# Will this change to a Trainium2 kernel pass its check?

The kernel runs 3 model parts in a row (internvit, dcn, santa) on the 8 cores of one Trainium2 chip. It is written with Tile and Bass and kept as a source tree under src/, which a build step joins into one file. The check builds it, runs it in the instruction-level simulator with the race detector on, and compares the outputs with a reference. The source before the change passes.

## The change

~~~diff
--- a/src/dcn/finish.py
+++ b/src/dcn/finish.py
@@ -61,6 +61,6 @@
         f.finish(out[3], d.y1, pp[0], pp[3], d.gn, d.bb, k.c.eps5, *(getattr(d, n + h) for n in ("xp", "stall", "mv", "rs") for h in "AB"))
         f.finish(z, d.h2allA, d.h2allB, k.stream.slot("d23"))
         turn_rows(k, f, d, m, s.y0a)
-        warm(k, pp[0][:, 0, :], 30)
+        warm(k, pp[0][:, 0, :], 8)
         f.end(pp[0], k.c.ones, lanes=("pe",))
 
--- a/src/internvit/enter.py
+++ b/src/internvit/enter.py
@@ -9,17 +9,16 @@
     with k.flows.section("vit_attention") as f:
         xs_loads(k, f, v)
         k.stream.issue(f, "su0")
-        norm = Norm1(k, f, v, [pp[i][:, j, :].bitcast(BF16).rearrange("p (k q) -> p k q", k=8) for i in (0, 3) for j in range(2)])
+        norm = Norm1(k, f, v, [pp[i][:].rearrange("p b (k q) -> p (b k) q", k=4) for i in (0, 3)])
         proj = Project(k, f, v)
         vbank = [pp[2][:, i, :].rearrange("p (b c) -> p b c", b=4) for i in range(2)]
         col = k.early.turn(f, None, pp[1][:, 0, :].bitcast(BF16))
         proj.scale_weights(col)
         proj.constants(pp[1][:, 1, :], col)
-        warm(k, pp[2][:, 1, :], 24)
+        warm(k, pp[2][:, 1, :], 12)
         for b in range(8):
             norm.scale(b)
             norm.turn(b)
-            warm(k, pp[2][:, 1, :], 6)
             if b == 4:
                 xa = [norm.out[i] for i in range(4)]
                 f.pe.wait(proj.const, col)
@@ -31,7 +30,7 @@
         proj.spread(1, 1, pp[1][:, 0, :], proj.heads(1, 1, pp[1][:, 0, :], xb))
         turned = k.late.turn(f, norm.out[7], pp[3][:, 1, :].bitcast(BF16))
         ready = [m for marks in proj.done.values() for m in marks]
-        att.max_unit(f, 0, 0, [*ready, norm.out[5]])
+        att.max_unit(f, 0, 0, [*ready, norm.out[6]])
         proj.values(0, vbank[0], xa, 0)
         proj.values(0, vbank[0], xa, 1)
         att.max_unit(f, 0, 1, [turned])
--- a/src/internvit/ln1.py
+++ b/src/internvit/ln1.py
@@ -1,7 +1,7 @@
 import concourse.bass as bass
 from src.internvit import config as cfg
 from src.common.types import ACT, ALU, LOG_EXP, P
-DVE_COPIES = (2, 4, 6)
+DVE_COPIES = (3, 5)
 def statistics(k, v):
     nc, ins, c = k.nc, k.ins, k.c
     with k.flows.section("vit_statistics") as f:
@@ -56,7 +56,7 @@
         bank = self.banks[b % n]
         f.pe.wait(self.scaled[b], self.out.get(b - n))
         for j in range(cfg.KB):
-            ins = nc.tensor.transpose(bank[:, j, :], v.xn[:, b % 3, j * P : (j + 1) * P], k.c.ident[:])
+            ins = nc.tensor.matmul(bank[:, j, :], v.xn[:, b % 3, j * P : (j + 1) * P], k.c.ident[:], start=True, stop=True)
         self.turned[b] = f.pe.tick(ins)
         lane, copy = (f.dve, nc.vector.tensor_copy) if b in DVE_COPIES else (f.act, nc.scalar.copy)
         lane.wait(self.turned[b])
--- a/src/schedule.py
+++ b/src/schedule.py
@@ -26,7 +26,7 @@
     more += [(s, over("rows2", splan.ROWS_Y1, 8, 2)), (s, over("rows3", splan.ROWS_Y2, 10))]
     for layer, tensors in more:
         vars(layer).update(vars(tensors))
-    d.shared = {n + h: k.nc.dram_tensor(f"all_{n}{h}", [8, P, 512], BF16, addr_space="Shared") for n in ("x1", "h1") for h in "AB"}
+    d.shared = {n + h: k.nc.dram_tensor(f"all_{n}{h}", [8, P, 512], BF16, addr_space="Shared") for n, h in (("h1", "A"), ("x1", "B"), ("h1", "B"))}
     k.early = Pack(k, vit.EARLY, v.pk0, v.cols0, v.cols0b)
     k.late = Pack(k, vit.LATE, v.pk1, v.cols1, v.cols1b)
     k.tail = Pack(k, dcn.COLUMNS + santa.COLUMNS, d.pk2, d.cols2)
@@ -46,7 +46,7 @@
         rows(o[0:P, :].rearrange("p (r c) -> p r c", r=8), s.every2[:])
         rows(o[P:192, :].rearrange("p (r c) -> p r c", r=8), s.every3[0:64])
 def arrivals(v, m, d, s):
-    return [v.mrall, v.gotA, v.gotB, *(getattr(m, n + h) for n in "hg" for h in "AB"), d.yT, *d.shared.values(), d.stallA, d.stallB, d.h2allA, d.h2allB, s.st3all, s.yall, s.every0, s.every1, s.got0, s.got1, s.every2, s.every3]
+    return [v.mrall, v.gotA, v.gotB, *(getattr(m, n + h) for n in "hg" for h in "AB"), d.yT, d.x1allA, *d.shared.values(), d.stallA, d.stallB, d.h2allA, d.h2allB, s.st3all, s.yall, s.every0, s.every1, s.got0, s.got1, s.every2, s.every3]
 def pair(line, out, mine):
     line.landed(line.to_sibling(out, mine), out)
 def run(k):
@@ -68,12 +68,11 @@
         line.landed(line.gather(d.yT[:], m.y0A[:], "R p k j -> S p R k j"), d.yT[:])
         vmlp.second_down(k, m)
         pair(line, m.gB[:], m.sB[:])
+        cross0.run(k, d)
+        line.landed(line.gather(d.x1allA[:], d.x1hA[:], "R p m c -> S p R m c"), d.x1allA[:])
+        for n, src, t in (("h1A", d.h1A, d.h1allA), ("x1B", d.x1hB, d.x1allB), ("h1B", d.h1B, d.h1allB)):
+            line.gather_shared(d.shared[n], t[:].rearrange("p r m c -> p r (m c)"), src[:].rearrange("p m c -> p (m c)"))
         vmlp.total(k, m)
-        cross0.run(k, d)
-        for h in "AB":
-            for n in ("x1", "h1"):
-                t, src = getattr(d, f"{n}all{h}"), getattr(d, ("x1h" if n == "x1" else n) + h)
-                line.gather_shared(d.shared[n + h], t[:].rearrange("p r m c -> p r (m c)"), src[:].rearrange("p m c -> p (m c)"))
         cross1.run(k, d)
         for h in "AB":
             for n, pattern in (("stall", "R p b c -> S p R b c"), ("h2all", "R p c -> S p R c")):
~~~

## Review

The diff changes the banks handed to Norm1, the transpose into a matmul, DVE_COPIES and a warm call inside the loop. This look opens src/internvit/ln1.py, named by the hunk, to ask what Norm1 waits on before each bank is written and copied.

~~~text
$ cat -n src/internvit/ln1.py | sed -n '1,75p'
1	import concourse.bass as bass
2	from src.internvit import config as cfg
3	from src.common.types import ACT, ALU, LOG_EXP, P
4	DVE_COPIES = (2, 4, 6)
5	def statistics(k, v):
6	    nc, ins, c = k.nc, k.ins, k.c
7	    with k.flows.section("vit_statistics") as f:
8	        xl = f.load(f.sp, k.sems.own[0], v.xl[:], ins[cfg.N + "x"][bass.ds(k.spid * P, P), :])
9	        nc.scalar.preload_act_table_set(LOG_EXP)
10	        k.early.load(f, f.act, k.sems.early)
11	        e = f.load(f.act, k.sems.early, v.vrow[0:1, :], ins[cfg.N + "b_v"].rearrange("(o c) -> o c", o=1))
12	        f.finish(e, v.pk0, v.vrow)
13	        for b, n in enumerate("qkv"):
14	            f.finish(f.load(f.sp, k.sems.w[b], v.wraw[:, b], ins[cfg.N + "w_" + n].rearrange("(k p) c -> p k c", p=P)), v.wraw)
15	        for i in range(2):
16	            own = f.load(f.sp, k.sems.own[1], v.xo[64 * i : 64 * i + 64, :], ins[cfg.N + "x"][bass.ds(k.spid * cfg.OWN + cfg.HALF * i, cfg.OWN), :])
17	        f.finish(own, v.xo)
18	        f.finish(k.late.load(f, f.act, k.sems.late), v.pk1)
19	        f.dve.wait(xl)
20	        for i in range(2):
21	            m = f.dve.tick(nc.vector.bn_stats(v.st6[:, i, :], v.xl[:, 512 * i : 512 * i + 512]))
22	        f.dve.wait(m)
23	        m = f.dve.tick(nc.vector.bn_aggr(v.mr[:], v.st6[:]))
24	        f.act.wait(m)
25	        m = f.act.tick(nc.scalar.activation(v.mr[:, 1:2], v.mr[:, 1:2], ACT.Ln, bias=c.eps6[:]))
26	        f.act.wait(m)
27	        m = f.act.tick(nc.scalar.activation(v.mr[:, 1:2], v.mr[:, 1:2], ACT.Exp, scale=-0.5))
28	        f.finish(m, v.mr, v.xl, v.st6, c.eps6)
29	        fixed_parts(k, f, v)
30	def fixed_parts(k, f, v):
31	    nc = k.nc
32	    nc.gpsimd.memset(v.va[:, 0, :, 64:128], 1.0)
33	    f.finish(f.pool.tick(nc.gpsimd.memset(v.va[:, 1, :, 0:64], 1.0)), v.va)
34	    nc.vector.memset(v.mneg[:], 0.0)
35	    f.finish(f.dve.tick(nc.vector.memset(v.qa[64:128, :, :], 0.0)), v.qa, v.mneg)
36	    p = f.dve.tick(nc.vector.memset(v.ka[64:128, :, :], 0.0))
37	    f.dve.wait(p)
38	    f.finish(f.dve.tick(nc.vector.memset(v.ka[64:65, :, :], 1.0)), v.ka)
39	def xs_loads(k, f, v):
40	    f.dve.tick(k.nc.vector.tensor_copy(v.mrs[:], v.mrall[:]))
41	    there = (f.dve.sem, f.dve.n, f.dve.section)
42	    f.sp.wait(there)
43	    v.loaded = [f.load(f.sp, k.sems.x[b], v.xs[:, b, :], k.ins[cfg.N + "x"][b * P : (b + 1) * P, :]) for b in range(8)]
44	    f.dve.wait(there)
45	class Norm1:
46	    def __init__(self, k, f, v, banks):
47	        self.k, self.f, self.v, self.banks = k, f, v, banks
48	        self.scaled, self.turned, self.out = {}, {}, {}
49	    def scale(self, b):
50	        f, v, nc = self.f, self.v, self.k.nc
51	        f.dve.wait(v.loaded[b], self.turned.get(b - 3))
52	        self.scaled[b] = f.dve.tick(nc.vector.tensor_scalar(v.xn[:, b % 3, :], v.xs[:, b, :], v.mrs[:, b, 0:1], v.mrs[:, b, 1:2], ALU.subtract, ALU.mult))
53	    def turn(self, b):
54	        f, v, nc, k = self.f, self.v, self.k.nc, self.k
55	        n = len(self.banks)
56	        bank = self.banks[b % n]
57	        f.pe.wait(self.scaled[b], self.out.get(b - n))
58	        for j in range(cfg.KB):
59	            ins = nc.tensor.transpose(bank[:, j, :], v.xn[:, b % 3, j * P : (j + 1) * P], k.c.ident[:])
60	        self.turned[b] = f.pe.tick(ins)
61	        lane, copy = (f.dve, nc.vector.tensor_copy) if b in DVE_COPIES else (f.act, nc.scalar.copy)
62	        lane.wait(self.turned[b])
63	        self.out[b] = lane.tick(copy(v.xnT[:, :, b * P : (b + 1) * P], bank))
~~~

Norm1.turn waits on scaled[b] and out[b - n] (line 57), n being len(banks), and line 61 puts blocks 2, 4 and 6 on DVE, the rest on ACT. The banks come from src/internvit/enter.py, named in the diff. Which later instructions reuse pp[0] and pp[3], and what waits on norm.out do they carry?

~~~text
$ cat -n src/internvit/enter.py | sed -n '1,62p'
1	from src.internvit.ln1 import Norm1, xs_loads
2	from src.internvit.qkv import Project
3	from src.common.pe import warm
4	from src.common.types import BF16
5	def to_owners(line, mix, got):
6	    return line.swap(got[:], mix[:].rearrange("p (s q) -> p s q", s=8), "R p s q -> s p R q")
7	def run(k, v, att):
8	    pp = k.arena.pp
9	    with k.flows.section("vit_attention") as f:
10	        xs_loads(k, f, v)
11	        k.stream.issue(f, "su0")
12	        norm = Norm1(k, f, v, [pp[i][:, j, :].bitcast(BF16).rearrange("p (k q) -> p k q", k=8) for i in (0, 3) for j in range(2)])
13	        proj = Project(k, f, v)
14	        vbank = [pp[2][:, i, :].rearrange("p (b c) -> p b c", b=4) for i in range(2)]
15	        col = k.early.turn(f, None, pp[1][:, 0, :].bitcast(BF16))
16	        proj.scale_weights(col)
17	        proj.constants(pp[1][:, 1, :], col)
18	        warm(k, pp[2][:, 1, :], 24)
19	        for b in range(8):
20	            norm.scale(b)
21	            norm.turn(b)
22	            warm(k, pp[2][:, 1, :], 6)
23	            if b == 4:
24	                xa = [norm.out[i] for i in range(4)]
25	                f.pe.wait(proj.const, col)
26	                heads = proj.heads(1, 0, pp[1][:, 0, :], xa)
27	        proj.spread(1, 0, pp[1][:, 0, :], heads)
28	        xb = [norm.out[i] for i in range(4, 8)]
29	        proj.spread(0, 0, pp[1][:, 1, :], proj.heads(0, 0, pp[1][:, 1, :], xa))
30	        f.pe.wait(*proj.done[1, 0])
31	        proj.spread(1, 1, pp[1][:, 0, :], proj.heads(1, 1, pp[1][:, 0, :], xb))
32	        turned = k.late.turn(f, norm.out[7], pp[3][:, 1, :].bitcast(BF16))
33	        ready = [m for marks in proj.done.values() for m in marks]
34	        att.max_unit(f, 0, 0, [*ready, norm.out[5]])
35	        proj.values(0, vbank[0], xa, 0)
36	        proj.values(0, vbank[0], xa, 1)
37	        att.max_unit(f, 0, 1, [turned])
38	        proj.values(1, vbank[1], xb, 0)
39	        proj.values(1, vbank[1], xb, 1)
40	        att.max_unit(f, 0, 2)
41	        f.pe.wait(*proj.done[0, 0])
42	        proj.spread(0, 1, pp[1][:, 1, :], proj.heads(0, 1, pp[1][:, 1, :], xb))
43	        att.max_unit(f, 0, 3)
44	        projected = att.projected(f)
45	        att.max_row(f, 0)
46	        att.mixfree = [proj.done[1, 1][1], proj.done[0, 1][1]]
47	        f.pe.wait(*proj.done["v", 1], proj.done[0, 1][0])
48	        att.stage(f, 0, True)
49	        att.stage(f, 1, True, v.mixa)
50	        att.stage(f, 2, True, v.mixa)
51	        last = att.read[att.blocks - 1]
52	        f.finish(att.mixfree[1], v.mixa, v.rc)
53	        f.finish(att.exps[att.blocks - 1], pp[2])
54	        f.finish(att.row[3], v.qa, pp[0], pp[3])
55	        f.finish(last, pp[1], v.qa, v.ka, v.va, v.pT, k.c.ident)
56	        f.finish(norm.scaled[7], v.xs, v.mrall, v.mrs)
57	        f.finish(norm.turned[7], v.xn)
58	        f.finish(projected, v.xnT)
59	        for mark in (*proj.scaled, proj.constant):
60	            f.finish(mark, v.wraw)
61	        f.finish(proj.done[0, 1][1], v.cqk, v.cqs, v.cv, v.cols0)
62	        f.finish(proj.done[0, 1][0], v.cqs, v.cqk)
~~~

Even blocks now fill pp[0] and odd ones pp[3]; lines 32 and 34 pass norm.out[7] and norm.out[5] (6 in the change) to late.turn, which is handed pp[3][:, 1, :], and to att.max_unit; the banks that max_unit writes are not in these lines. In src/schedule.py, named in the diff: what precedes the gathers, and who uses arrivals?

~~~text
$ cat -n src/schedule.py | sed -n '1,80p'
1	from types import SimpleNamespace
2	from src.common import consts
3	from src.common.params import Pack
4	from src.common.types import BF16, P
5	from src.dcn import config as dcn
6	from src.dcn import cross0, cross1, finish, weights
7	from src.dcn import plan as dplan
8	from src.internvit import config as vit
9	from src.internvit import enter, half_b, ln1
10	from src.internvit import mlp as vmlp
11	from src.internvit import plan as vplan
12	from src.internvit.attend import Attend
13	from src.santa import config as santa
14	from src.santa import mlp as smlp
15	from src.santa import plan as splan
16	from src.santa.down import reduce
17	def setup(k):
18	    sem, ins = k.tc.alloc_semaphore, k.ins
19	    k.sems = SimpleNamespace(x=[sem(f"x{i}") for i in range(8)], own=[sem(f"own{i}") for i in range(2)], w=[sem(f"w{i}") for i in range(3)], early=sem("early"), late=sem("late"), tail=sem("tail"))
20	    consts.make(k)
21	    k.stream.plan(vit.loads(ins) + dcn.loads(ins) + santa.loads(ins), [*range(19), 0, 1, 6])
22	    place, over = k.arena.place, k.arena.over_slots
23	    v, m, d, s = place("vit", vplan.ENTER), place("mlp", vplan.MLP), place("dcn", dplan.PLACES), place("santa", splan.PLACES)
24	    more = [(d, place("dcn2", dplan.LATER)), (d, over("dcn3", dplan.OVER_UP, 2, 4)), (d, over("dcn4", dplan.OVER_C0, 10))]
25	    more += [(s, over("santa2", splan.OVER_UP, 2, 4)), (s, over("rows0", splan.ROWS_Y0A, 11)), (s, over("rows1", splan.ROWS_Y0B, 7))]
26	    more += [(s, over("rows2", splan.ROWS_Y1, 8, 2)), (s, over("rows3", splan.ROWS_Y2, 10))]
27	    for layer, tensors in more:
28	        vars(layer).update(vars(tensors))
29	    d.shared = {n + h: k.nc.dram_tensor(f"all_{n}{h}", [8, P, 512], BF16, addr_space="Shared") for n in ("x1", "h1") for h in "AB"}
30	    k.early = Pack(k, vit.EARLY, v.pk0, v.cols0, v.cols0b)
31	    k.late = Pack(k, vit.LATE, v.pk1, v.cols1, v.cols1b)
32	    k.tail = Pack(k, dcn.COLUMNS + santa.COLUMNS, d.pk2, d.cols2)
33	    k.pid, k.spid = k.nc.vector.partition_id(), k.nc.sync.partition_id()
34	    return v, m, d, s
35	def store(k, s, i):
36	    o = k.outs[i]
37	    rows = lambda out, in_: k.nc.sync.dma_start(out=out, in_=in_, cond=k.spid == 0)
38	    if i == 0:
39	        rows(o[0:512, :].rearrange("(b p) c -> p b c", p=P), s.y0a[:])
40	        for h in range(2):
41	            rows(o[512:1024, 512 * h : 512 * h + 512].rearrange("(r q) c -> q r c", r=8), s.every0[64 * h : 64 * h + 64])
42	    elif i == 1:
43	        for b in range(4):
44	            rows(o.rearrange("(b p) (r c) -> b p r c", p=P, r=8)[b], s.every1[:, :, b, :])
45	    else:
46	        rows(o[0:P, :].rearrange("p (r c) -> p r c", r=8), s.every2[:])
47	        rows(o[P:192, :].rearrange("p (r c) -> p r c", r=8), s.every3[0:64])
48	def arrivals(v, m, d, s):
49	    return [v.mrall, v.gotA, v.gotB, *(getattr(m, n + h) for n in "hg" for h in "AB"), d.yT, *d.shared.values(), d.stallA, d.stallB, d.h2allA, d.h2allB, s.st3all, s.yall, s.every0, s.every1, s.got0, s.got1, s.every2, s.every3]
50	def pair(line, out, mine):
51	    line.landed(line.to_sibling(out, mine), out)
52	def run(k):
53	    v, m, d, s = setup(k)
54	    pp, tiles = k.arena.pp, arrivals(v, m, d, s)
55	    att = Attend(k, v, (pp[0], pp[3]), [pp[2][:, i, :] for i in range(2)], [pp[1][:, i, :] for i in range(2)])
56	    with k.x.line(len(tiles), [t[tuple(slice(None) for _ in t.shape)] for t in tiles]) as line:
57	        ln1.statistics(k, v)
58	        line.landed(line.gather(v.mrall[:], v.mr[:], "R p c -> S p R c"), v.mrall[:])
59	        enter.run(k, v, att)
60	        line.landed(enter.to_owners(line, v.mixa, v.gotA), v.gotA[:])
61	        half_b.run(k, v, m, att)
62	        line.landed(enter.to_owners(line, v.mixb, v.gotB), v.gotB[:])
63	        pair(line, m.hA[:, 1], m.hA[:, 0])
64	        vmlp.first(k, v, m)
65	        pair(line, m.hB[:, 1], m.hB[:, 0])
66	        pair(line, m.gA[:], m.sA[:])
67	        vmlp.second_up(k, m, lambda f: weights.load_rows(k, f, d, (s.bd, santa.N + "b_down")), lambda f: weights.fold(k, f))
68	        line.landed(line.gather(d.yT[:], m.y0A[:], "R p k j -> S p R k j"), d.yT[:])
69	        vmlp.second_down(k, m)
70	        pair(line, m.gB[:], m.sB[:])
71	        vmlp.total(k, m)
72	        cross0.run(k, d)
73	        for h in "AB":
74	            for n in ("x1", "h1"):
75	                t, src = getattr(d, f"{n}all{h}"), getattr(d, ("x1h" if n == "x1" else n) + h)
76	                line.gather_shared(d.shared[n + h], t[:].rearrange("p r m c -> p r (m c)"), src[:].rearrange("p m c -> p (m c)"))
77	        cross1.run(k, d)
78	        for h in "AB":
79	            for n, pattern in (("stall", "R p b c -> S p R b c"), ("h2all", "R p c -> S p R c")):
80	                t, src = getattr(d, n + h), getattr(d, n[:2] + h)
~~~

The diff replaces one line.gather_shared with line.gather and line.landed for d.x1allA, and removes the x1A entry of d.shared. This look asks where gather, gather_shared, landed and the function total are defined, and which lines place, read or write x1allA, x1hA and x1all.

~~~text
$ grep -rnE 'def (gather|gather_shared|landed|swap|to_sibling|total|warm|max_unit|turn|projected)\b|x1all|x1h|h1all|\"x1|d\.shared|arrivals' src
src/internvit/mlp.py:69:def total(k, m):
src/internvit/attend.py:13:    def max_unit(self, f, s, qb, after=()):
src/internvit/attend.py:25:    def projected(self, f):
src/internvit/ln1.py:53:    def turn(self, b):
src/schedule.py:29:    d.shared = {n + h: k.nc.dram_tensor(f"all_{n}{h}", [8, P, 512], BF16, addr_space="Shared") for n in ("x1", "h1") for h in "AB"}
src/schedule.py:48:def arrivals(v, m, d, s):
src/schedule.py:49:    return [v.mrall, v.gotA, v.gotB, *(getattr(m, n + h) for n in "hg" for h in "AB"), d.yT, *d.shared.values(), d.stallA, d.stallB, d.h2allA, d.h2allB, s.st3all, s.yall, s.every0, s.every1, s.got0, s.got1, s.every2, s.every3]
src/schedule.py:54:    pp, tiles = k.arena.pp, arrivals(v, m, d, s)
src/schedule.py:74:            for n in ("x1", "h1"):
src/schedule.py:75:                t, src = getattr(d, f"{n}all{h}"), getattr(d, ("x1h" if n == "x1" else n) + h)
src/schedule.py:76:                line.gather_shared(d.shared[n + h], t[:].rearrange("p r m c -> p r (m c)"), src[:].rearrange("p m c -> p (m c)"))
src/dcn/cross0.py:21:            x1, x1h, h1 = (getattr(d, n + h) for n in ("x1", "x1h", "h1"))
src/dcn/cross0.py:29:                xm = f.act.tick(nc.scalar.copy(x1h[:, m, :], x1[:, m, :]))
src/dcn/cross0.py:30:            f.finish(xm, x1, x1h)
src/dcn/plan.py:4:    "x1hA": ([2, 256], BF16, 49152),
src/dcn/plan.py:6:    "x1A": ([2, 256], F32, 57344),
src/dcn/plan.py:7:    "x1B": ([2, 256], F32, 63488),
src/dcn/plan.py:8:    "x1hB": ([2, 256], BF16, 65536),
src/dcn/plan.py:31:    "x1allA": ([8, 2, 256], BF16, 0),
src/dcn/plan.py:32:    "x1allB": ([8, 2, 256], BF16, 8192),
src/dcn/plan.py:33:    "h1allA": ([8, 2, 256], BF16, 16384),
src/dcn/plan.py:34:    "h1allB": ([8, 2, 256], BF16, 24576),
src/dcn/cross1.py:10:            x1, x2, xp, st, h2, x1all, h1all = (getattr(d, n + h) for n in ("x1", "x2", "xp", "st", "h2", "x1all", "h1all"))
src/dcn/cross1.py:12:            z = product(k, f, z1, w1, lambda j: x1all[:, j // 2, j % 2, :], 16)
src/dcn/cross1.py:13:            f.finish(z, x1all)
src/dcn/cross1.py:27:                ins = nc.tensor.matmul(z2, w2[:, j, :], h1all[:, j // 2, j % 2, :], start=j == 0, stop=j == 15)
src/dcn/cross1.py:29:            f.finish(z, h1all)
src/common/params.py:15:    def turn(self, f, loaded, psum):
src/common/exchange.py:11:    def gather(self, out, mine, pattern):
src/common/exchange.py:14:    def gather_shared(self, shared, out, mine):
src/common/exchange.py:17:    def swap(self, out, mine, pattern):
src/common/exchange.py:20:    def to_sibling(self, out, mine):
src/common/exchange.py:38:    def landed(self, arrival, *tiles):
src/common/pe.py:2:def warm(k, bank, n):
~~~

The last result defines gather, gather_shared and landed in src/common/exchange.py and places x1allA at src/dcn/plan.py:31 at offset 0. schedule.py puts four pair calls, total and cross0.run before the old gathers. Hazards now: remote writes to x1allA over another tenant, and pieces counted differently. What do gather and gather_shared do?

~~~text
$ cat -n src/common/exchange.py | sed -n '1,60p'
1	from contextlib import contextmanager
2	from concourse import mybir
3	from concourse.replica_groups import get_cc_xor_peer_info, get_hbm_peer
4	from src.common.types import CORES, GROUPS
5	class Line:
6	    def __init__(self, tc, cc):
7	        self.tc, self.cc, self.used = tc, cc, 0
8	    def _sem(self):
9	        self.used += 1
10	        return self.cc.sems[self.used - 1]
11	    def gather(self, out, mine, pattern):
12	        sem = self._sem()
13	        return sem, self.cc.remote_dma_broadcast_einops(out, mine, remote_sem=sem, repeat=pattern)
14	    def gather_shared(self, shared, out, mine):
15	        self.landed(self.gather(shared[:, :, :], mine, "R p c -> S R p c"), shared[:, :, :])
16	        self.tc.nc.sync.dma_start(out=out, in_=shared.rearrange("r p c -> p r c"))
17	    def swap(self, out, mine, pattern):
18	        sem = self._sem()
19	        return sem, self.cc.remote_dma_broadcast_einops(out, mine, remote_sem=sem, rearrange=pattern)
20	    def to_sibling(self, out, mine):
21	        sem = self._sem()
22	        for arm in self.tc.SwitchCoreId([mybir.EngineType.Pool], n=128):
23	            peer = get_hbm_peer(arm.pa)
24	            self.cc.remote_dma(out, mine, remote_sem=sem, pid=peer.peer_pid, routing_id=peer.peer_routing_id, dma_engine_mask=peer.peer_dma_mask)
25	        return sem, 16
26	    def to_first(self, slot, mine, every):
27	        sem = self._sem()
28	        route = lambda core, rank, node: get_cc_xor_peer_info(core, rank, node_id_4=node)
29	        total = sum(bin(route(r, r, 0).peer_dma_mask).count("1") for r in range(1, CORES))
30	        self.tc.nc.sync.dma_start(out=slot(0), in_=mine)
31	        for arm in self.tc.SwitchCoreId([mybir.EngineType.Pool], n=128):
32	            rank = arm.logical % CORES
33	            if rank:
34	                to = route(arm.logical, rank, arm.node_id_4)
35	                self.cc.remote_dma(slot(rank), mine, remote_sem=sem, pid=to.peer_pid, routing_id=to.peer_routing_id, dma_engine_mask=to.peer_dma_mask)
36	            else:
37	                self.cc.wait_inc(sem, total, acquire=[every[:]])
38	    def landed(self, arrival, *tiles):
39	        self.cc.wait_inc(arrival[0], arrival[1], acquire=list(tiles))
40	class Exchange:
41	    def __init__(self, k):
42	        self.k = k
43	    @contextmanager
44	    def line(self, n, outs):
45	        with self.k.tc.collective(replica_groups=GROUPS, sems=n, shared_outs=outs) as cc:
46	            yield Line(self.k.tc, cc)
~~~

exchange.py line 13 writes straight into the receivers' tile, while line 16 fetches from DRAM by the core's own DMA; line 45 passes the arrivals as shared_outs to collective. So x1allA is now itself a declared target of remote writes. Which bytes does src/dcn/plan.py, named by the last grep, give it and its neighbours, including x1hA and yT?

~~~text
$ cat -n src/dcn/plan.py | sed -n '1,60p'
1	from src.common.types import BF16, F32
2	PLACES = {
3	    "yT": ([8, 8, 64], BF16, 0),
4	    "x1hA": ([2, 256], BF16, 49152),
5	    "own": ([8, 2, 64], BF16, 55296),
6	    "x1A": ([2, 256], F32, 57344),
7	    "x1B": ([2, 256], F32, 63488),
8	    "x1hB": ([2, 256], BF16, 65536),
9	    "h1A": ([2, 256], BF16, 66560),
10	    "gn": ([256], BF16, 69632),
11	    "bn": ([256], BF16, 70144),
12	    "bd3": ([256], BF16, 70656),
13	    "bb": ([256], F32, 71168),
14	    "pk2": ([128], BF16, 72192),
15	    "cols2": ([47], F32, 72448),
16	    "stallA": ([8, 2, 6], F32, 76512),
17	    "stallB": ([8, 2, 6], F32, 76896),
18	    "st3": ([3, 6], F32, 77280),
19	    "stA": ([2, 6], F32, 77376),
20	    "stB": ([2, 6], F32, 77440),
21	    "mvA": ([2, 2], F32, 77504),
22	    "mvB": ([2, 2], F32, 77536),
23	    "rsA": ([2], F32, 77568),
24	    "rsB": ([2], F32, 77600),
25	    "bc0": ([2], F32, 77728),
26	    "h1B": ([2, 256], BF16, 77824),
27	    "h2allA": ([8, 256], BF16, 79872),
28	    "h2allB": ([8, 256], BF16, 83968),
29	}
30	OVER_UP = {
31	    "x1allA": ([8, 2, 256], BF16, 0),
32	    "x1allB": ([8, 2, 256], BF16, 8192),
33	    "h1allA": ([8, 2, 256], BF16, 16384),
34	    "h1allB": ([8, 2, 256], BF16, 24576),
35	}
36	OVER_C0 = {
37	    "x2A": ([2, 256], F32, 0),
38	    "x2B": ([2, 256], F32, 2048),
39	    "xpA": ([2, 256], F32, 4096),
40	    "xpB": ([2, 256], F32, 6144),
41	}
42	LATER = {
43	    "h2A": ([256], BF16, 45056),
44	    "h2B": ([256], BF16, 45568),
45	    "y1": ([4, 256], BF16, 47104),
46	    "y1T": ([2, 192], BF16, 49152),
47	}
~~~

plan.py line 31 puts x1allA at offset 0 of OVER_UP, which schedule.py line 24 lays with over and the arguments 2 and 4; yT and x1hA lie elsewhere, in PLACES. So a weight slot shares its bytes. How do over_slots and slot place these?

~~~text
$ grep -rnE 'def (place|over_slots|slot|plan|issue|section|finish|end)\b|over_slots|stream\.(slot|issue|plan)|stream\.[a-z]+\(|self\.slots|SLOT|tile_overlap|_tile\(|\"(vu|su|mu|up|wu)[0-9a-z]*\"' src
src/internvit/norm2.py:15:        w = [k.stream.view("wo0"), k.stream.view("wo1")]
src/internvit/norm2.py:40:    def finish(self):
src/internvit/feed.py:10:        w = [k.stream.view(f"up{g // 2 * 2 + i}") for i in range(2)]
src/internvit/feed.py:26:        w = k.stream.view(f"down{j // 4}")
src/internvit/mlp.py:11:        k.stream.issue(f, "sd2", o)
src/internvit/mlp.py:12:        f.finish(o, v.gotB, k.stream.slot("wo0"), k.stream.slot("wo1"))
src/internvit/mlp.py:27:        f.finish(up.done[3], m.hA, *(k.stream.slot(f"up{j}") for j in range(4)))
src/internvit/mlp.py:46:        f.finish(m0, m.hB, *(k.stream.slot(f"up{j}") for j in range(4)))
src/internvit/mlp.py:52:        k.stream.issue(f, "sd3", done)
src/internvit/mlp.py:65:    f.finish(done, m.hid, *(k.stream.slot(f"down{j}") for j in range(4)))
src/internvit/half_b.py:38:        f.finish(o, k.stream.slot("wo0"), k.stream.slot("wo1"))
src/internvit/enter.py:11:        k.stream.issue(f, "su0")
src/schedule.py:21:    k.stream.plan(vit.loads(ins) + dcn.loads(ins) + santa.loads(ins), [*range(19), 0, 1, 6])
src/schedule.py:22:    place, over = k.arena.place, k.arena.over_slots
src/dcn/cross0.py:18:        wc, wd = k.stream.view("c0"), k.stream.view("d1")
src/dcn/cross0.py:38:        f.finish(z, d.yT, k.stream.slot("c0"), k.stream.slot("d1"))
src/dcn/finish.py:35:        w3 = k.stream.view("d23", 1)
src/dcn/finish.py:62:        f.finish(z, d.h2allA, d.h2allB, k.stream.slot("d23"))
src/dcn/weights.py:6:        w = k.stream.view(key)
src/dcn/weights.py:7:        k.stream.ready(f.dve, key)
src/dcn/weights.py:9:        f.finish(m, k.stream.slot(key))
src/dcn/cross1.py:8:        w1, w2 = k.stream.view("c1"), k.stream.view("d23", 0)
src/dcn/cross1.py:42:        f.finish(tm, k.c.identf, k.stream.slot("c1"), k.stream.slot("d23"))
src/common/arena.py:4:SLOTS, SLOT_BYTES = 15, 8192
src/common/arena.py:6:LATE_SLOTS, LATE_AT = 4, 8192
src/common/arena.py:8:CONST_AT = RING_AT + SLOTS * SLOT_BYTES
src/common/arena.py:20:        self.ring = [self._at(f"ring{i}", [SLOT_BYTES // 2], BF16, RING_AT + i * SLOT_BYTES) for i in range(SLOTS)]
src/common/arena.py:21:        self.ring += [self._at(f"ring{SLOTS + i}", [SLOT_BYTES // 2], BF16, WORK_AT + LATE_AT + i * SLOT_BYTES) for i in range(LATE_SLOTS)]
src/common/arena.py:23:    def over_slots(self, layer, places, slot, n=1):
src/common/arena.py:24:        return self.place(layer, places, RING_AT + slot * SLOT_BYTES, n * SLOT_BYTES)
src/common/arena.py:27:    def place(self, layer, places, area=WORK_AT, limit=WORK_BYTES):
src/common/flow.py:25:    def finish(self, mark, *tensors):
src/common/flow.py:27:    def end(self, *tensors, lanes=ENGINES):
src/common/flow.py:38:    def section(self, name):
src/common/stream.py:5:        self.keys, self.loads, self.slots, self.marks = [], {}, {}, {}
src/common/stream.py:7:    def plan(self, loads, slots):
src/common/stream.py:10:            self.loads[key], self.slots[key] = parts, slot
src/common/stream.py:11:    def slot(self, key):
src/common/stream.py:12:        return self.arena.ring[self.slots[key]]
src/common/stream.py:19:    def issue(self, flow, upto, credit=None):
(45 lines in all)
~~~

arena.py lines 4 and 24 make each slot 8192 bytes, so x1allA, 8192 bytes from the start of slot 2, takes up that slot; mlp.py lines 27 and 46 finish the up slots, whose slot numbers are likely 2 to 5. Where in src/internvit/mlp.py are the up weights last read, against y0A, the source of yT?

~~~text
$ cat -n src/internvit/mlp.py | sed -n '1,80p'
1	from src.internvit import config as cfg
2	from src.internvit.feed import Up, down
3	from src.internvit.norm2 import Half
4	from src.common.pe import warm
5	from src.common.types import ALU, GELU, wide
6	def first(k, v, m):
7	    nc, pp = k.nc, k.arena.pp
8	    with k.flows.section("vit_mlp_a") as f:
9	        b = Half(k, f, v, m, "B", pp[3][:, 1, 0:128], f.pool)
10	        o = b.project(pp[3][:, 0, :].rearrange("p (k q) -> p k q", k=8))
11	        k.stream.issue(f, "sd2", o)
12	        f.finish(o, v.gotB, k.stream.slot("wo0"), k.stream.slot("wo1"))
13	        b.residual()
14	        up = Up(k, f, m, "A")
15	        up.part(0)
16	        b.mean()
17	        b.center()
18	        up.part(1)
19	        b.variance()
20	        b.finish()
21	        b.carry()
22	        nc.scalar.preload_act_table_set(GELU)
23	        for g in range(4):
24	            if g > 1:
25	                up.part(g)
26	            up.gelu(g)
27	        f.finish(up.done[3], m.hA, *(k.stream.slot(f"up{j}") for j in range(4)))
28	        f.finish(b.rsm, pp[3], k.c.eps6)
29	        f.finish(b.sqm, m.xhB)
30	        f.finish(b.varied, m.xhB, m.sqB, m.rsB, k.c.ones)
31	        f.finish(b.carried, m.rsB, m.cB, m.x2B, v.xb, m.db)
32	        f.finish(up.out[3], pp[0], pp[1])
33	        share(k, f, m, "A", pp[2], down(k, f, m, pp[2], up.out), b.carried)
34	def second_up(k, m, beside, fold):
35	    with k.flows.section("vit_up_b") as f:
36	        beside(f)
37	        up = Up(k, f, m, "B")
38	        for g in range(4):
39	            up.part(g)
40	            up.gelu(g)
41	        fold(f)
42	        warm(k, k.arena.pp[2][:, 0, :], 40)
43	        f.pool.wait(up.done[3])
44	        add(k, f, m, "A")
45	        m0 = up.done[3]
46	        f.finish(m0, m.hB, *(k.stream.slot(f"up{j}") for j in range(4)))
47	        f.finish(up.out[3], m.hid, k.late.cols, k.arena.pp[0], k.arena.pp[1])
48	        f.end(k.arena.pp[2], k.c.ones, lanes=("pe",))
49	def second_down(k, m):
50	    with k.flows.section("vit_down_b") as f:
51	        done = down(k, f, m, k.arena.pp[3], None)
52	        k.stream.issue(f, "sd3", done)
53	        share(k, f, m, "B", k.arena.pp[3], done, None)
54	def share(k, f, m, h, pair, done, carried):
55	    nc = k.nc
56	    out = pair[:].rearrange("p b (m q) -> p (b m) q", m=4)
57	    ls = wide(k.late.block(cfg.N + "ls_m", cfg.KB), cfg.OWN)
58	    c, x2, s = (getattr(m, n + h) for n in ("c", "x2", "s"))
59	    f.dve.wait(done, carried)
60	    f.finish(f.dve.tick(nc.vector.tensor_mul(s[:], out[:, :, 64:128], ls)), s)
61	    t = f.dve.tick(nc.vector.tensor_mul(c[:], out[:, :, 0:64], ls))
62	    f.dve.wait(t)
63	    o = f.dve.tick(nc.vector.tensor_add(c[:], c[:], x2[:]))
64	    f.finish(o, c, x2, pair, k.late.cols)
65	    f.finish(done, m.hid, *(k.stream.slot(f"down{j}") for j in range(4)))
66	def add(k, f, m, h):
67	    c, g, y = (getattr(m, n + h) for n in ("c", "g", "y0"))
68	    f.finish(f.pool.tick(k.nc.gpsimd.tensor_tensor(y[:], c[:], g[:], ALU.add)), c, g, y)
69	def total(k, m):
70	    with k.flows.section("vit_total_b") as f:
71	        add(k, f, m, "B")
~~~

mlp.py line 43 makes Pool wait for up.done[3] before add writes y0A, so each y0A piece follows its core's up reads. The move of total (line 71) is open: its add for "B", which frees cB and gB and writes y0B, is now called after cross0.run. Do cB, gB or y0B in src/internvit/plan.py share bytes with x1hA, own, x1A or h1A?

~~~text
$ cat -n src/internvit/plan.py | sed -n '1,80p'
1	from src.common.types import BF16, F32
2	ENTER = {
3	    "xs": ([8, 1024], BF16, 0),
4	    "xn": ([3, 1024], BF16, 16384),
5	    "xnT": ([8, 1024], BF16, 22528),
6	    "xl": ([1024], BF16, 16384),
7	    "pT": ([4, 512], BF16, 81920),
8	    "rc": ([512], F32, 86016),
9	    "wraw": ([3, 8, 128], BF16, 79872),
10	    "ws": ([3, 8, 128], BF16, 45056),
11	    "qa": ([2, 1024], BF16, 51200),
12	    "ka": ([2, 1024], BF16, 55296),
13	    "va": ([2, 8, 128], BF16, 59392),
14	    "mixa": ([512], BF16, 63488),
15	    "mixb": ([512], BF16, 64512),
16	    "gotA": ([8, 64], BF16, 65536),
17	    "gotB": ([8, 64], BF16, 66560),
18	    "xo": ([1024], BF16, 67584),
19	    "xb": ([8, 128], F32, 69632),
20	    "pk0": ([128], BF16, 73728),
21	    "pk1": ([128], BF16, 73984),
22	    "cols0": ([18], F32, 74496),
23	    "cols0b": ([18], BF16, 74592),
24	    "cols1": ([64], F32, 74656),
25	    "cols1b": ([64], BF16, 74912),
26	    "vrow": ([128], BF16, 75168),
27	    "cqk": ([2], F32, 75424),
28	    "cqs": ([1], F32, 75456),
29	    "cv": ([128], F32, 75488),
30	    "st6": ([2, 6], F32, 76000),
31	    "mr": ([2], F32, 76064),
32	    "mrall": ([8, 2], F32, 76096),
33	    "mrs": ([8, 2], F32, 76224),
34	    "mneg": ([2, 4, 72], BF16, 76512),
35	}
36	MLP = {
37	    "hA": ([2, 8, 64], BF16, 79872),
38	    "xhA": ([8, 64], BF16, 81920),
39	    "xhB": ([8, 64], BF16, 82944),
40	    "sqA": ([8, 64], BF16, 83968),
41	    "sqB": ([8, 64], BF16, 84992),
42	    "rsA": ([64], F32, 86016),
43	    "rsB": ([64], F32, 86272),
44	    "x2A": ([8, 64], F32, 40960),
45	    "cA": ([8, 64], F32, 43008),
46	    "x2B": ([8, 64], F32, 45056),
47	    "cB": ([8, 64], F32, 47104),
48	    "sA": ([8, 64], BF16, 49152),
49	    "sB": ([8, 64], BF16, 50176),
50	    "hid": ([16, 128], BF16, 51200),
51	    "y0A": ([8, 64], BF16, 59392),
52	    "y0B": ([8, 64], BF16, 60416),
53	    "y0r": ([512], BF16, 61440),
54	    "hB": ([2, 8, 64], BF16, 67584),
55	    "ob": ([8], F32, 77664),
56	    "db": ([8], F32, 77696),
57	    "gA": ([8, 64], BF16, 77824),
58	    "gB": ([8, 64], BF16, 78848),
59	}
~~~

No overlap there: cB is 47104 to 49152, gB 78848 to 79872, y0B 60416 to 61440, while x1hA starts at 49152, x1A ends at 59392 and h1B ends at 78848. Next hazard: enter.py line 34 changes max_unit's wait. Which bank does max_unit, found at src/internvit/attend.py:13, write for each unit, and after what?

~~~text
$ cat -n src/internvit/attend.py | sed -n '1,60p'
1	from src.internvit import config as cfg
2	from src.common.types import ACT, ALU, AX, P
3	STAGES = [(0, 0), (0, 1), (1, 0), (1, 1)]
4	RING = 4
5	UNITS_AT = (0, 1, 3, 4)
6	class Attend:
7	    def __init__(self, k, v, maxbufs, scorebanks, mixbanks):
8	        self.k, self.v, self.maxbufs, self.scorebanks, self.mixbanks = k, v, maxbufs, scorebanks, mixbanks
9	        self.units, self.free = 0, [None, None]
10	        self.exps, self.summed = {}, {}
11	        self.blocks, self.read = 0, {}
12	        self.row, self.mixfree, self.rcfree = {}, [None, None], None
13	    def max_unit(self, f, s, qb, after=()):
14	        half, h = STAGES[s]
15	        v, nc = self.v, self.k.nc
16	        u = self.units % 2
17	        buf, q = self.maxbufs[u], half * cfg.HALF + qb * P
18	        f.pe.wait(self.free[u], *after)
19	        for j in range(2):
20	            ins = nc.tensor.matmul(buf[:, j, :], v.qa[:, h, q : q + P], v.ka[:, h, 512 * j : 512 * j + 512], start=True, stop=True)
21	        m = f.pe.tick(ins)
22	        f.dve.wait(m)
23	        self.free[u] = f.dve.tick(nc.vector.tensor_reduce(v.mneg[:, s % 2, qb, 64:65], buf[:], AX.XY, ALU.max, negate=True))
24	        self.units += 1
25	    def projected(self, f):
26	        return (f.pe.sem, f.pe.n, f.pe.section)
27	    def max_row(self, f, s):
28	        half, h = STAGES[s]
29	        v, nc = self.v, self.k.nc
30	        u = self.units % 2
31	        buf = self.maxbufs[u][:, 0, :].bitcast(v.mneg.dtype)
32	        f.pe.wait(self.free[u], self.free[1 - u])
33	        for qb in range(4):
34	            ins = nc.tensor.transpose(buf[0:72, qb * P : (qb + 1) * P], v.mneg[:, s % 2, qb, :], self.k.c.ident[:])
35	        m = self.rowed = f.pe.tick(ins)
36	        f.dve.wait(m)
37	        self.free[u] = self.row[s] = f.dve.tick(nc.vector.tensor_copy(v.qa[64:65, h, half * cfg.HALF : (half + 1) * cfg.HALF], buf[64:65, 0:512]))
38	        self.units += 1
39	    def score(self, f, s, kb):
40	        half, h = STAGES[s]
41	        v, nc = self.v, self.k.nc
42	        n = self.blocks
43	        f.pe.wait(self.row[s], self.exps.get(n - 2))
44	        bank = self.scorebanks[n % 2]
45	        m = f.pe.tick(nc.tensor.matmul(bank, v.ka[:, h, kb * P : (kb + 1) * P], v.qa[:, h, half * cfg.HALF : (half + 1) * cfg.HALF], start=True, stop=True))
46	        f.act.wait(m, self.read.get(n - RING))
47	        self.exps[n] = f.act.tick(nc.scalar.activation(v.pT[:, n % RING, :], bank, ACT.Exp))
48	        self.blocks += 1
49	    def mix(self, f, s, kb):
50	        h = STAGES[s][1]
51	        v, nc = self.v, self.k.nc
52	        n = self.blocks - 1 - (self.last - kb)
53	        f.pe.wait(self.exps[n], self.mixfree[s % 2] if kb == 0 else None)
54	        self.read[n] = f.pe.tick(nc.tensor.matmul(self.mixbanks[s % 2], v.va[:, h, kb, :], v.pT[:, n % RING, :], start=kb == 0, stop=kb == 7))
55	    def invert(self, f, s, step):
56	        h = STAGES[s][1]
57	        v, nc = self.v, self.k.nc
58	        a, z = slice(64 * h, 64 * h + 64), slice(64 - 64 * h, P - 64 * h)
59	        rc = v.rc[a, :]
60	        if step == 0:
~~~

max_unit 0 writes both halves of pp[0], unit 1 those of pp[3]; blocks 0, 2, 4, 6 now use pp[0] and wait 6 is the last of them, while late.turn waits for 7. Still open: how collective treats x1allA as shared_outs over a slot loaded and released inside the line. Where does lib define that?

~~~text
$ grep -rnE 'shared_outs|def (collective|wait_inc|remote_dma_broadcast_einops)\b' lib/concourse
(library or docs, not printed)
~~~

The grep pointed to tile.py 980, where the out tensor must be among shared_outs, and to collective at 2266; its placement rules were not shown. The last thing to decide is the remote write: does src/dcn/cross0.py, found by the x1h grep, make x1hA depend on all pieces of yT, and does it touch Pool or y0B?

~~~text
$ cat -n src/dcn/cross0.py | sed -n '1,45p'
1	import concourse.bass as bass
2	from src.dcn import config as cfg
3	from src.dcn import weights
4	from src.common.types import ACT, ALU, BF16, P
5	def product(k, f, bank, w, rhs, n):
6	    for m in range(2):
7	        for j in range(n):
8	            ins = k.nc.tensor.matmul(bank[:, m, :], w[:, j, m * P : (m + 1) * P], rhs(j), start=j == 0, stop=j == n - 1)
9	    return f.pe.tick(ins)
10	def four(ap):
11	    return ap.rearrange("p (r q) -> p r q", r=4)
12	def run(k, d):
13	    nc, pp = k.nc, k.arena.pp
14	    with k.flows.section("dcn_cross0") as f:
15	        const = weights.columns(k, f, d, pp[0][:, 0, :].bitcast(BF16))
16	        f.dve.wait(const)
17	        own = f.dve.tick(nc.vector.tensor_copy(d.own[:], d.yT[:, :, bass.ds((k.pid % 4) * 2, 2), :]))
18	        wc, wd = k.stream.view("c0"), k.stream.view("d1")
19	        marks = []
20	        for i, h in enumerate("AB"):
21	            x1, x1h, h1 = (getattr(d, n + h) for n in ("x1", "x1h", "h1"))
22	            zc, zd = (pp[j][:, i, :].rearrange("p (m q) -> p m q", m=2) for j in (2, 1))
23	            rhs = lambda j: d.yT[:, 4 * i : 4 * i + 4, j, :]
24	            z = product(k, f, zc, wc, rhs, 8)
25	            f.dve.wait(z, own)
26	            for m in range(2):
27	                ins = nc.vector.scalar_tensor_tensor(four(x1[:, m, :]), four(zc[:, m, :]), d.bc0[:, m : m + 1], d.own[:, 4 * i : 4 * i + 4, m, :], ALU.add, ALU.mult)
28	                f.act.wait(f.dve.tick(ins))
29	                xm = f.act.tick(nc.scalar.copy(x1h[:, m, :], x1[:, m, :]))
30	            f.finish(xm, x1, x1h)
31	            z = product(k, f, zd, wd, rhs, 8)
32	            f.act.wait(z, const)
33	            for m in range(2):
34	                ins = nc.scalar.activation(h1[:, m, :], zd[:, m, :], ACT.Relu, bias=k.tail.col(cfg.N + "b_d1", m))
35	            hm = f.act.tick(ins)
36	            f.finish(hm, h1)
37	        f.finish(hm, pp[0], pp[1], pp[2], d.own, d.bc0, d.bb, d.bn, d.bd3, d.pk2, d.cols2, k.c.ident)
38	        f.finish(z, d.yT, k.stream.slot("c0"), k.stream.slot("d1"))
~~~

The last lines showed that x1hA needs the whole of yT: line 17 copies own from its eight pieces and line 25 waits for own, and run names neither Pool nor y0B. The collective body in tile.py stays unread, so its treatment of x1allA is weighed as open. Does the check agree that the kernel passes?

## Verdict

1. Norm1 gets two f32 bank pairs instead of four bf16 banks. ln1.py:57 waits for out[b-2] before refilling; matmul(xn, ident) has the operand order of attend.py:20 and yields the same transpose.
2. Before, block 5 was the last ACT copy from pp[0]. Now blocks 0, 2, 4 and 6 use pp[0] and norm.out[6] guards max_unit 0; late.turn takes out[7], and max_unit 1 takes turned, for pp[3]. DVE copies 3 and 5 wait for turns that need out[1] and out[3]; no cycle follows from those lines.
3. The removed warm calls carry no mark in the lines read.
4. total is now called after cross0.run. cB (47104-49152), gB (78848-79872) and y0B (60416-61440) miss x1hA, own, x1A, x1B, x1hB, h1A and h1B, so no tile of cross0 waits for total.
5. The weightiest risk: x1allA, at slot 2, was filled by its own core from DRAM; now other cores write it. Slot 2 likely holds up0. mlp.py:43 makes Pool wait for up.done[3] before writing y0A, whose gather fills yT. cross0.py:17 and 25 make x1hA wait for all eight yT pieces, so every receiver has finished its up reads.
6. The arrival count stays equal: one d.shared entry leaves, d.x1allA enters. The body of collective was not read, so its treatment of this tile remains open, but likely like that of yT.

Forecast: passes.

## The check

~~~text
tile_stack_internvit_dcn_santa.py: 34 modules, 1341 lines
Relative error of output 0 in the simulator: 2.823e-03
Relative error of output 1 in the simulator: 4.413e-03
Relative error of output 2 in the simulator: 5.022e-03
1 passed
~~~

## What the pass rests on

The kernel passed, with errors of 2.823e-03, 4.413e-03 and 5.022e-03; the treatment of x1allA by collective was not shown, only that it held. The wait of Pool for up.done[3] at src/internvit/mlp.py:43 is the candidate. Does src/common/flow.py, printed by the grep for section, add another order from the PE reads to y0A?

~~~text
$ cat -n src/common/flow.py | sed -n '1,75p'
1	from contextlib import contextmanager
2	ENGINES = ("pe", "act", "dve", "pool", "sp")
3	SETS = 3
4	class Lane:
5	    def __init__(self, eng, sem, section):
6	        self.eng, self.sem, self.section, self.n, self.seen = eng, sem, section, 0, {}
7	    def tick(self, ins):
8	        ins.then_inc(self.sem, 1)
9	        self.n += 1
10	        return (self.sem, self.n, self.section)
11	    def wait(self, *marks):
12	        for mark in marks:
13	            if mark is not None and mark[2] == self.section and self.seen.get(id(mark[0]), 0) < mark[1]:
14	                self.seen[id(mark[0])] = mark[1]
15	                self.eng.wait_ge(mark[0], mark[1])
16	class Flow:
17	    def __init__(self, done, lanes, section):
18	        self.done, self.lanes, self.section, self.loads = done, lanes, section, {}
19	        for name, lane in lanes.items():
20	            setattr(self, name, lane)
21	    def load(self, lane, sem, out, in_):
22	        lane.eng.dma_start(out=out, in_=in_).then_inc(sem, 16)
23	        self.loads[sem] = self.loads.get(sem, 0) + 16
24	        return (sem, self.loads[sem], self.section)
25	    def finish(self, mark, *tensors):
26	        self.done.setdefault(mark[:2], []).extend(t[:] for t in tensors)
27	    def end(self, *tensors, lanes=ENGINES):
28	        for name in lanes:
29	            if self.lanes[name].n:
30	                self.finish((self.lanes[name].sem, self.lanes[name].n), *tensors)
31	class Flows:
32	    def __init__(self, tc):
33	        nc = tc.nc
34	        self.tc, self.count = tc, 0
35	        self.engines = dict(pe=nc.tensor, act=nc.scalar, dve=nc.vector, pool=nc.gpsimd, sp=nc.sync)
36	        self.sems = [{e: tc.alloc_semaphore(f"{e}{i}") for e in ENGINES} for i in range(SETS)]
37	    @contextmanager
38	    def section(self, name):
39	        sems = self.sems[self.count % SETS]
40	        self.count += 1
41	        done = {}
42	        flow = Flow(done, {e: Lane(self.engines[e], sems[e], self.count) for e in ENGINES}, self.count)
43	        with self.tc.tile_critical(name=name, done=done):
44	            yield flow
45	            for lane in flow.lanes.values():
46	                if lane.n:
47	                    done.setdefault((lane.sem, lane.n), [])
48	            for sem, n in flow.loads.items():
49	                done.setdefault((sem, n), [])
~~~

Each finish call (flow.py line 26) puts its tensors on one mark: mlp.py line 46 puts the up slots on the PE mark, line 68 puts y0A on the Pool mark, so line 43 is the link shown between them. The lib grep pointed to tile.py 727 and 952. What does wait_inc there order beyond its acquire tiles?

~~~text
$ cat -n lib/concourse/tile.py | sed -n '727,800p'
(library or docs, not printed)
~~~

The same grep pointed to remote_dma_broadcast_einops at tile.py 952. Line 43 of mlp.py matters in the run when the send itself brings no wait for the up reads. Does this function make a send wait for earlier accesses on the sender or on the receiver?

~~~text
$ cat -n lib/concourse/tile.py | sed -n '952,1030p'
(library or docs, not printed)
~~~

The lines name arrivals in wait_inc and the token, entry wait and declared target of the send; they show no wait for PE reads on a receiver. Up could still tie Pool to PE otherwise. Does src/internvit/feed.py, imported at mlp.py:2, use Pool in part or gelu, and which PE tick is done[3]?

~~~text
$ cat -n src/internvit/feed.py | sed -n '1,40p'
1	from src.internvit import config as cfg
2	from src.common.types import ACT, P
3	class Up:
4	    def __init__(self, k, f, m, half):
5	        self.k, self.f, self.m, self.done, self.out = k, f, m, {}, {}
6	        self.h = getattr(m, "h" + half)
7	        self.banks = [k.arena.pp[g // 2][:, g % 2, :].rearrange("p (m q) -> p m q", m=4) for g in range(4)]
8	    def part(self, g):
9	        k, f, nc = self.k, self.f, self.k.nc
10	        w = [k.stream.view(f"up{g // 2 * 2 + i}") for i in range(2)]
11	        for i in range(4):
12	            c = (g % 2 * 4 + i) * P
13	            for j in range(cfg.KB):
14	                ins = nc.tensor.matmul(self.banks[g][:, i, :], w[j // 4][:, j % 4, c : c + P], self.h[:, :, j, :], start=j == 0, stop=j == cfg.KB - 1)
15	        self.done[g] = f.pe.tick(ins)
16	    def gelu(self, g):
17	        f, nc = self.f, self.k.nc
18	        f.act.wait(self.done[g])
19	        for i in range(4):
20	            ins = nc.scalar.activation(self.m.hid[:, 4 * g + i, :], self.banks[g][:, i, :], ACT.Gelu_apprx_tanh, bias=self.k.late.col(cfg.N + "b_up", 4 * g + i))
21	        self.out[g] = f.act.tick(ins)
22	def down(k, f, m, pair, hid):
23	    nc = k.nc
24	    out = pair[:].rearrange("p b (m q) -> p (b m) q", m=4)
25	    for j in range(16):
26	        w = k.stream.view(f"down{j // 4}")
27	        if hid:
28	            f.pe.wait(hid[j // 4])
29	        for i in range(8):
30	            ins = nc.tensor.matmul(out[:, i, :], w[:, j % 4, i * P : (i + 1) * P], m.hid[:, j, :], start=j == 0 and i % 4 == 0, stop=j == 15, skip_group_check=True)
31	    return f.pe.tick(ins)
~~~

Part and gelu in feed.py name PE and ACT; up0, likely slot 2, is read in parts 0 and 1, and done[3] follows both on PE. The calls to beside and fold in second_up remain. Does src/dcn/weights.py, printed by an earlier grep, put any Pool wait on a PE mark there?

~~~text
$ cat -n src/dcn/weights.py | sed -n '1,50p'
1	from src.dcn import config as cfg
2	from src.common.types import ALU, P
3	def fold(k, f):
4	    nc = k.nc
5	    for key in ("c0", "d1"):
6	        w = k.stream.view(key)
7	        k.stream.ready(f.dve, key)
8	        m = f.dve.tick(nc.vector.tensor_add(w[:, 0:8, :], w[:, 0:8, :], w[:, 8:16, :]))
9	        f.finish(m, k.stream.slot(key))
10	def load_rows(k, f, d, *more):
11	    k.tail.load(f, f.sp, k.sems.tail)
12	    rows = ((d.gn, cfg.N + "g_n"), (d.bn, cfg.N + "b_n"), (d.bd3, cfg.N + "b_d3"), *more)
13	    for t, n in rows:
14	        mark = f.load(f.sp, k.sems.tail, t[:], k.ins[n][:].partition_broadcast(P))
15	    f.finish(mark, d.pk2, *(t for t, _ in rows))
16	def columns(k, f, d, psum):
17	    nc = k.nc
18	    m = k.tail.turn(f, None, psum)
19	    f.dve.wait(m)
20	    nc.vector.tensor_scalar(d.bc0[:], k.tail.block(cfg.N + "b_c0", 2), 1.0, None, ALU.add)
21	    return f.dve.tick(nc.vector.tensor_add(d.bb[:], d.bn[:], d.bd3[:]))
~~~

The lines of weights.py put DVE ticks and SP loads there and no Pool wait, so line 43 is the link found from the up reads to y0A. Its removal leaves the marks that release the up slots and y0A as they are. Does the run then report the remote write into x1allA as unordered with those reads?

The wait of Pool for up.done[3] at src/internvit/mlp.py:43 makes y0A, and with it the yT piece every core sends, follow that core's reads of the up weights. Cross0 needs all yT pieces, so another core's direct write into x1allA, laid over slot 2 and so likely over up0, follows those reads too. Without the wait, y0A can leave while PE still has up matmuls to read, and nothing seen orders a remote core's write into x1allA after them.

~~~diff
--- a/src/internvit/mlp.py
+++ b/src/internvit/mlp.py
@@ -40,7 +40,6 @@
             up.gelu(g)
         fold(f)
         warm(k, k.arena.pp[2][:, 0, :], 40)
-        f.pool.wait(up.done[3])
         add(k, f, m, "A")
         m0 = up.done[3]
         f.finish(m0, m.hB, *(k.stream.slot(f"up{j}") for j in range(4)))
~~~

Data race: the build should pass, and the race detector likely stops the run with a RaceCondition between a remote DMA write into x1allA and PE matmuls that read the up weights in slot 2.

~~~text
tile_stack_internvit_dcn_santa.py: 34 modules, 1340 lines
E   concourse.bass_interp.WorkerRaceCondition: Worker process crashed during simulation: 2 (exit code 1), 4 (exit code 1), 5 (exit code 1), 6 (exit code 1), 7 (exit code 1)
E   Worker 2 raised bass_rust.RaceCondition: Multi-core race on timed_kernel/dcn3_x1allA_221: prior op issued by core 1, current op issued by core 6 (detected on core 1)
E   WRITE(timed_kernel/dcn3_x1allA_221) without proper synchronization with prior op READ(timed_kernel/ring2_96) which is core 1 PE instruction #763, but this WRITE is only synchronized with core 1 PE instructions through #759.
E   Prior Instruction I-1934 :  PE Matmult out=[dt.float32@pp0_set:[[1024, 128], [1, 128]]] in=[dt.bfloat16@timed_kernel/mlp_hB_181_set+192:[[1024, 128], [512, 2], [1, 64]], dt.bfloat16@timed_kernel/ring2_96_set+3072:[[4096, 128], [1, 128]]] start_tensor_calc=False stop_tensor_calc=False tile_size=(128, 128) tile_position=(0, 0)  layer=timed_kernel
E   Current Instruction I-2502 :  PL RemoteDMABroadcastHostgenTriggerAnt wait:S[DMAHOSTGEN0_88]>=48 out=[dt.bfloat16@timed_kernel/dcn3_x1allA_221_set:[[4096, 128], [1, 4096]]] in=[dt.bfloat16@timed_kernel/dcn_x1hA_187_set:[[512, 128], [1, 512]]] contiguous_bytes=1024 remote_sem=159 remote_sem_name=collective_8_88 local_sem_update=SyncUpdate(sync_type='semaphore', id=176, ant_name='DMAHOSTGEN1_88', update_mode='sem-add-imm', update_value=16, update_reg=None) src_stride_d=0 src_stride_i=262144 src_stride_j=0 dst_stride_s=1024 dst_stride_i=262144 dst_stride_j=0 dim_i=128 dim_j=1 dst_shared=False cce=0 cce_dtype=0 replica_group_size=8 port_peer_only=False  layer=timed_kernel
E   Prior READ AP: PhysicalAccessPattern(ap=[[4096, 128], [1, 128]], offset=3072, dtype=dt.bfloat16, dynamic_ap_info=None, memref='timed_kernel/ring2_96', memsetref='timed_kernel/ring2_96_set', shape_register=None, bass_ap=None)
E   Current WRITE AP: PhysicalAccessPattern(ap=[[4096, 128], [1, 512]], offset=3072, dtype=dt.bfloat16, dynamic_ap_info=None, memref='timed_kernel/dcn3_x1allA_221', memsetref='timed_kernel/dcn3_x1allA_221_set', shape_register=None, bass_ap=None)
E   Shadow view of prior READ:645
E   Shadow view of current WRITE:1090
E   Prior Instruction Traceback:
E     File "test_sim_stack_internvit_dcn_santa.py", line 1161, in test_tile_stack_internvit_dcn_santa
E       _rtest()
E     File "test_sim_stack_internvit_dcn_santa.py", line 867, in test_tile_stack_internvit_dcn_santa
E       _ret = tile_stack_internvit_dcn_santa_kernel(tc, ins, outs)
E     File "src/main.py:23, in tile_stack_internvit_dcn_santa_kernel
E       schedule__run(k)
E     File "src/schedule.py:67, in schedule__run
E       internvit_mlp__second_up(k, m, lambda f: dcn_weights__load_rows(k, f, d, (s.bd, santa_config__N + "b_down")), lambda f: dcn_weights__fold(k, f))
E     File "src/internvit/mlp.py:39, in internvit_mlp__second_up
E       up.part(g)
E     File "src/internvit/feed.py:14, in part
E       ins = nc.tensor.matmul(self.banks[g][:, i, :], w[j // 4][:, j % 4, c : c + common_types__P], self.h[:, :, j, :], start=j == 0, stop=j == internvit_config__KB - 1)
E   Current Instruction Traceback:
E     File "test_sim_stack_internvit_dcn_santa.py", line 1161, in test_tile_stack_internvit_dcn_santa
E       _rtest()
E     File "test_sim_stack_internvit_dcn_santa.py", line 867, in test_tile_stack_internvit_dcn_santa
E       _ret = tile_stack_internvit_dcn_santa_kernel(tc, ins, outs)
E     File "src/main.py:23, in tile_stack_internvit_dcn_santa_kernel
E       schedule__run(k)
E     File "src/schedule.py:72, in schedule__run
E       line.landed(line.gather(d.x1allA[:], d.x1hA[:], "R p m c -> S p R m c"), d.x1allA[:])
E     File "src/common/exchange.py:13, in gather
E       return sem, self.cc.remote_dma_broadcast_einops(out, mine, remote_sem=sem, repeat=pattern)
E     File "concourse/tile.py", line 989, in remote_dma_broadcast_einops
E     File "concourse/bass.py", line 830, in remote_dma_broadcast_einops
E   (The other workers' errors are in this exception's `raised`, and on stderr.)
1 failed
~~~

## Why

The changed kernel lets other cores write x1allA directly, over ring2, which up.part reads. At src/internvit/mlp.py:43 Pool waits for up.done[3] before add writes y0A; y0A is gathered into yT, and src/dcn/cross0.py:17 and 25 make x1hA, the source of the write, depend on all eight yT pieces. The changed kernel passed; with line 43 removed, Worker 2 raised RaceCondition: core 6's write was synchronized with core 1's PE only through #759, while #763 read ring2. The runs do not isolate the new PSUM banks, the removed warm calls or the later call of total.

In these runs, the direct remote write into x1allA, over a weight slot, held while Pool's write of y0A waited for the up reads, and raced once that wait was gone.

Read before the verdict: src/internvit/ln1.py:1-75, src/internvit/enter.py:1-62, src/schedule.py:1-80, src/common/exchange.py:1-60, src/dcn/plan.py:1-60, src/internvit/mlp.py:1-80, src/internvit/plan.py:1-80, src/internvit/attend.py:1-60, src/dcn/cross0.py:1-45.
